# Will this change to a Trainium2 kernel pass its check?

The kernel runs 3 model parts in a row (tinyllama, hgrn, minicpm2) on the 8 cores of one Trainium2 chip. It is written with Tile and Bass and kept as a source tree under src/, which a build step joins into one file. The check builds it, runs it in the instruction-level simulator with the race detector on, and compares the outputs with a reference. The source before the change passes.

## The change

~~~diff
--- a/src/hgrn/plan.py
+++ b/src/hgrn/plan.py
@@ -8,10 +8,10 @@
     ("keep", 768, "gatesA", "gatesB", 4), ("leave", 768, "gatesA", "gatesB", 2), ("feed", 768, "gatesA", "gatesB", 4),
     ("lift2", 768, "gatesA", "gatesB", 2), ("side2", 384, "gatesA", "gatesB", 4), ("trail", 768, "gatesA", "gatesB", 4),
     ("z", 384, "gatesA", "mix", 4), ("z_full", 3072, "upB", "proj2B"), ("z_half", 3456, "upB", "proj2B"),
-    ("xn2", 1536, "downB", "proj3", 2), ("xg2", 768, "downB", "mix", 2), ("xg2_allA", 6144, "gatesA", "proj3"), ("xg2_allB", 6144, "up2", "proj3"),
+    ("xn2", 1536, "downB", "proj3", 2), ("xg2", 768, "downB", "mix", 2), ("xg2_allA", 6144, "upB", "proj3"), ("xg2_allB", 6144, "gatesB", "proj3"),
     ("row4", 768, "mid", "proj3", 2), ("hid2", 1536, "mid", "proj3", 3),
-    ("part2", 6144, "up2", "up3", 2), ("recv2A", 6144, "up2", "proj3"), ("recv2T", 768, "up2", "proj3"), ("recv2D", 5376, "scores", "proj3"),
-    ("y1", 1536, "up2", "fin3"), ("x3", 100, "tail", "up3"), ("x3_all", 832, "up2", "qkv3"),
+    ("part2", 6144, "up2", "up3", 2), ("recv2A", 6144, "gatesB", "proj3"), ("recv2T", 768, "gatesB", "proj3"), ("recv2D", 5376, "tail", "proj3"),
+    ("y1", 1536, "up2", "fin3"), ("x3", 100, "tail", "up3"), ("x3_all", 832, "gatesB", "qkv3"),
 ]
 def rows_192(name):
     def fill(ins, t):
@@ -24,9 +24,9 @@
 LOADS = [
     Load("wg2", "upA", "gatesB", by_ktiles(KT, 640, 4, lambda ins: [(0, ins["hgrn_w_f"]), (256, ins["hgrn_w_u"]), (448, ins["hgrn_w_y"])])),
     Load("wp2", "upA", "proj2B", rows_192("hgrn_w_o_own")),
-    Load("wgu2", "upA", "proj3", _gate_up[:1]),
+    Load("wgu2", "upB", "proj3", _gate_up[:1]),
     Load("wgu2_rest", "gatesA", "proj3", _gate_up[1:]),
-    Load("wd2", "upA", "proj3", by_ktiles(4, 1536, 2, lambda ins: [(0, ins["hgrn_w_mdown"])])),
+    Load("wd2", "gatesB", "proj3", by_ktiles(4, 1536, 2, lambda ins: [(0, ins["hgrn_w_mdown"])])),
 ]
 def join_ends(cx):
     for t in cx.stream.arrived["wg2"]:
--- a/src/minicpm2/plan.py
+++ b/src/minicpm2/plan.py
@@ -9,10 +9,10 @@
     ("qz", 1880, "up2", "scores"), ("own3", 48, "up2", "mix"), ("spread3", 48, "mix", "mix"),
     ("p3", 1284, "scores", "mix"), ("pT3", 720, "mix", "mix"), ("p_new", 144, "up2", "mix"),
     ("m4", 768, "mix", "mix"), ("mA", 48, "mix", "fin3"), ("mB", 48, "mix", "fin3"),
-    ("m_full", 384, "scores", "proj3"), ("m_half", 448, "scores", "proj3"),
-    ("xn3", 192, "proj3", "proj3"), ("sq3", 96, "proj3", "proj3"), ("x4", 100, "proj3", "fin3"), ("x4_all", 832, "scores", "fin3"),
+    ("m_full", 384, "tail", "proj3"), ("m_half", 448, "tail", "proj3"),
+    ("xn3", 192, "proj3", "proj3"), ("sq3", 96, "proj3", "proj3"), ("x4", 100, "proj3", "fin3"), ("x4_all", 832, "tail", "fin3"),
     ("h4", KT * 24 * 2, "up3", "up3"), ("side3", 960, "up3", "up3"), ("hid3", 960, "up3", "up3"), ("hidT3", 192, "up3", "up3"),
-    ("part3", 768, "up3", "fin3"), ("y2", 768, "fin3", "fin3"), ("recv3", 6144, "scores", "fin3"),
+    ("part3", 768, "up3", "fin3"), ("y2", 768, "fin3", "fin3"), ("recv3", 6144, "tail", "fin3"),
 ]
 STEP = 6
 def _past(name):
@@ -26,11 +26,11 @@
 def _down(ins, t):
     return [(t[:], ins["minicpm2_w_down"].rearrange("(k p) n -> p k n", p=120))]
 LOADS = [
-    Load("k_past", "upA", "proj2B", _past("minicpm2_k_past")),
+    Load("k_past", "gatesA", "mid", _past("minicpm2_k_past")),
     Load("wq3", "up2", "qkv3", by_ktiles(KT, 320, 12, lambda ins: [(at, ins["minicpm2_w_" + x]) for at, x in ((0, "q"), (192, "k"), (256, "v"))])),
-    Load("v_past", "gatesB", "mix", _past("minicpm2_v_past")),
-    Load("wp3", "upA", "proj3", rows_192("minicpm2_w_o_own")),
-    Load("wgu3", "up2", "up3", by_ktiles(KT, 960, 3, lambda ins: [(0, ins["minicpm2_w_gate"]), (480, ins["minicpm2_w_up"])])),
+    Load("v_past", "up2", "mix", _past("minicpm2_v_past")),
+    Load("wp3", "gatesB", "proj3", rows_192("minicpm2_w_o_own")),
+    Load("wgu3", "tail", "up3", by_ktiles(KT, 960, 3, lambda ins: [(0, ins["minicpm2_w_gate"]), (480, ins["minicpm2_w_up"])])),
     Load("wd3", "tail", "up3", [([120, 4, 1536], _down)]),
 ]
 EXCHANGES = {
--- a/src/minicpm2/qkv.py
+++ b/src/minicpm2/qkv.py
@@ -30,19 +30,20 @@
     yield last
     flat = cx.tile("flat3", [SEQS, 5, 2, 32], F32)
     nc.vector.tensor_scalar(out=flat[:], in0=ps[:].rearrange("t (h s e) -> t h s e", s=2, e=32), scalar1=scale[:], scalar2=None, op0=ALU.mult)
-    nc.vector.tensor_copy(cx["new_v"][:SEQS], flat[:, 4].rearrange("t s e -> t (s e)"))
+    nc.gpsimd.tensor_copy(cx["new_v"][:SEQS], flat[:, 4].rearrange("t s e -> t (s e)"))
     turned = _rotate(cx, flat)
     yield
     _place(cx, turned)
 def _rotate(cx, flat):
     nc, a = cx.nc, cx["angles3"]
-    cos, sin = (a[:, i, :].unsqueeze(1).to_broadcast([SEQS, 4, 32]) for i in range(2))
+    cos, sin = (a[:, i, :].unsqueeze(1).to_broadcast([SEQS, 8, 32]) for i in range(2))
     out = cx.tile("turned3", [SEQS, 4, 2, 32], BF16)
-    straight, crossed = cx.tile("rot3", [SEQS, 2, 4, 32], F32), cx.tile("rot3", [SEQS, 2, 4, 32], F32)
-    for s in range(2):
-        nc.vector.tensor_tensor(out=straight[:, s], in0=flat[:, 0:4, s, :], in1=cos, op=ALU.mult)
-        nc.vector.tensor_tensor(out=crossed[:, s], in0=flat[:, 0:4, 1 - s, :], in1=sin, op=ALU.mult)
-        nc.vector.tensor_tensor(out=out[:, :, s, :], in0=straight[:, s], in1=crossed[:, s], op=ALU.add if s else ALU.subtract)
+    heads = flat[:, 0:4].rearrange("t h s e -> t (h s) e")
+    straight, crossed = cx.tile("rot3", [SEQS, 4, 2, 32], F32), cx.tile("rot3", [SEQS, 4, 2, 32], F32)
+    nc.vector.tensor_tensor(out=straight[:].rearrange("t h s e -> t (h s) e"), in0=heads, in1=cos, op=ALU.mult)
+    nc.vector.tensor_tensor(out=crossed[:].rearrange("t h s e -> t (h s) e"), in0=heads, in1=sin, op=ALU.mult)
+    nc.vector.tensor_tensor(out=out[:, :, 0], in0=straight[:, :, 0], in1=crossed[:, :, 1], op=ALU.subtract)
+    nc.vector.tensor_tensor(out=out[:, :, 1], in0=straight[:, :, 1], in1=crossed[:, :, 0], op=ALU.add)
     return out
 def _place(cx, turned):
     nc, kT, qz = cx.nc, cx["kT3"], cx["qz"]
--- a/src/schedule.py
+++ b/src/schedule.py
@@ -12,8 +12,8 @@
 BUFFERS = consts.BUFFERS + p1.BUFFERS + p2.BUFFERS + p3.BUFFERS + [b for load in LOADS for b in load.buffers()]
 EXCHANGES = p1.EXCHANGES | p2.EXCHANGES | p3.EXCHANGES
 GROUPS = (
-    ("mixA", "mixB", "xg1A", "xg1B"), ("part1A",), ("y0gA",), ("zA",), ("part1B", "xg2A"), ("y0gB",), ("zB",),
-    ("xg2B", "part2A", "part2T", "x3", "y0A", "y0B"), ("m", "part2D", "y1A", "x4", "y1B", "y2"),
+    ("mixA", "mixB", "xg1A", "xg1B"), ("part1A", "y0gA"), ("zA", "part1B", "xg2A", "y0gB"),
+    ("zB", "xg2B", "part2A", "part2T", "x3"), ("y0A", "y0B", "m", "part2D", "y1A", "x4", "y1B", "y2"),
 )
 ORDERED = {getattr(mybir.EngineType, e) for e in ("PE", "Activation", "DVE", "Pool", "SP")}
 ANY = tuple(range(7))
@@ -48,7 +48,7 @@
     go(project1.run(cx, A, 0), project1.run(cx, B, 1))
     up, scale = mlp1.up_by_rows(cx, A), mlp1.row(cx, A)
     cx.stream.hold(some(up, 1))
-    cx.stream.feed("wd1", "wg2", "wp2", "k_past")
+    cx.stream.feed("wd1", "wg2", "wp2")
     some(up, 6)
     some(scale, 1)
     some(up, 3)
@@ -70,8 +70,9 @@
     some(up, 1)
     go(summed)
     cx.stream.hold(some(up, 1))
-    cx.stream.feed("wgu2", "wd2", "wp3")
+    cx.stream.feed("wgu2")
     go(up)
+    cx.stream.feed("k_past")
     cx.stream.feed("wgu2_rest", count=1)
     p2.join_ends(cx)
     go(gates.run(cx, A, (0, 1, 2, 3, 4)), scan.run(cx, A))
@@ -82,7 +83,7 @@
     go(projected)
     turning = cache.turn(cx, lambda: cx.spare)
     cx.spare = (2, 3)
-    some(turning, 6)
+    go(turning)
     summed, up, scale = finish1.reduce(cx, B, 6), mlp2.up(cx, A, A, (0, 1, 4, 5), early=True), mlp2.row(cx, A)
     some(summed, 1)
     some(scale, 1)
@@ -91,23 +92,19 @@
     some(up, 1)
     gated = gates.run(cx, B, (0, 1, 2, 3, 4))
     cx.stream.hold(some(gated, 1))
-    cx.stream.feed("v_past")
+    cx.stream.feed("wd2", "wp3")
     go(gated, scan.run(cx, B))
     qkv3.prepare(cx)
     down, projected = mlp2.down(cx, A, ANY), project2.run(cx, B, 6)
     some(up, 1)
     go(up)
     cx.stream.hold(some(down, 1))
-    cx.stream.feed("wq3")
-    cx.stream.feed("wgu3", count=2)
+    cx.stream.feed("v_past", "wq3")
     some(down, 5)
     some(projected, 1)
-    cx.spare = (2, 3)
-    some(turning, 3)
-    go(projected, down, turning)
+    go(projected, down)
     tail, scale = mlp2.up(cx, TAIL, B, ANY, early=True), mlp2.row(cx, B)
-    cx.stream.hold(some(tail, 1))
-    cx.stream.feed("wgu3", "wd3")
+    some(tail, 1)
     go(scale, tail, mlp2.down(cx, TAIL, ANY))
 def minicpm2(cx):
     body = (unit for stage in (mlp2.up(cx, BODY, B, (0, 1, 2)), mlp2.down(cx, BODY, (0, 1, 2))) for unit in stage)
@@ -116,7 +113,8 @@
     go(finish2.reduce(cx, TAIL, B, 6))
     some(body, 1)
     asking = qkv3.run(cx)
-    some(asking, 1)
+    cx.stream.hold(some(asking, 1))
+    cx.stream.feed("wgu3", "wd3")
     some(body, 1)
     go(asking, finish1.store(cx, A, 6))
     scored = scores.run(cx)
--- a/src/tinyllama/plan.py
+++ b/src/tinyllama/plan.py
@@ -12,8 +12,8 @@
     ("mixT", 768, "attn", "upA", 2), ("mix_all", 6144, "in", "proj", 2),
     ("xn1", 1536, "proj", "mid", 2), ("xg1", 768, "proj", "upB", 2), ("xg1_allA", 6144, "in", "upA"), ("xg1_allB", 6144, "in", "upB"),
     ("row2", 768, "upA", "upB", 2), ("hid1A", 2304, "upA", "upB"), ("hid1B", 2304, "upA", "downB"),
-    ("part1", 6144, "upA", "gatesB"), ("recv1A", 6144, "proj", "upB"), ("recv1B", 6144, "gatesA", "mid"),
-    ("y0", 768, "upB", "mix", 2), ("y0g", 768, "upB", "tail", 2), ("y0g_all", 6144, "upA", "gatesB"),
+    ("part1", 6144, "upA", "gatesB"), ("recv1A", 6144, "proj", "upB"), ("recv1B", 6144, "upB", "mid"),
+    ("y0", 768, "upB", "mix", 2), ("y0g", 768, "upB", "tail", 2), ("y0g_allA", 6144, "upA", "gatesA"), ("y0g_allB", 6144, "upB", "gatesB"),
 ]
 def _p_major(name, chunk):
     def piece(k):
~~~

## Review

The diff splits y0g_all into y0g_allA and y0g_allB in src/tinyllama/plan.py and merges entries of GROUPS in src/schedule.py. Which lines of src read y0g_all, GROUPS, EXCHANGES, BUFFERS or the stream's hold and feed, and does any of them use the old name?

~~~text
$ grep -rnE 'y0g|GROUPS|EXCHANGES|BUFFERS|def hold|def feed|\.arrived|_all\b|_all"|_all[AB]' src
src/minicpm2/mlp.py:7:    h, scale = gained(cx, cx["x4_all"], "minicpm2_g_m", "h4")
src/minicpm2/project.py:21:    cx.exchange.send_words("x4", cx["x4_all"], x4)
src/minicpm2/plan.py:5:BUFFERS = [
src/minicpm2/plan.py:13:    ("xn3", 192, "proj3", "proj3"), ("sq3", 96, "proj3", "proj3"), ("x4", 100, "proj3", "fin3"), ("x4_all", 832, "scores", "fin3"),
src/minicpm2/plan.py:25:    return cx.stream.arrived[name][b // STEP][:, b % STEP, k * 64 : k * 64 + 64]
src/minicpm2/plan.py:36:EXCHANGES = {
src/minicpm2/plan.py:38:    "x4": [("x4_all", "", [128, 8, 50], BF16)],
src/minicpm2/finish.py:4:    nc, x = cx.nc, cx["x4_all"]
src/minicpm2/qkv.py:26:    h, scale = gained(cx, cx["x3_all"], "minicpm2_g_a", "h3")
src/schedule.py:12:BUFFERS = consts.BUFFERS + p1.BUFFERS + p2.BUFFERS + p3.BUFFERS + [b for load in LOADS for b in load.buffers()]
src/schedule.py:13:EXCHANGES = p1.EXCHANGES | p2.EXCHANGES | p3.EXCHANGES
src/schedule.py:14:GROUPS = (
src/schedule.py:15:    ("mixA", "mixB", "xg1A", "xg1B"), ("part1A",), ("y0gA",), ("zA",), ("part1B", "xg2A"), ("y0gB",), ("zB",),
src/schedule.py:21:    places = arena.solve(BUFFERS)
src/schedule.py:41:    cx.exchange = Exchange(cx, [[(name, EXCHANGES[name]) for name in group] for group in GROUPS])
src/common/stream.py:19:        self.arrived = {load.name: [] for load in loads}
src/common/stream.py:21:    def feed(self, *names, count=None):
src/common/stream.py:23:            todo = self.loads[name].pieces[len(self.arrived[name]) :]
src/common/stream.py:26:    def hold(self, instruction):
src/common/stream.py:31:        tile = cx.tile(f"{name}.{len(self.arrived[name])}", shape, BF16)
src/common/stream.py:43:        self.arrived[name].append(tile)
src/common/stream.py:45:        for tile in [tile for load in (name, *more) for tile in self.arrived[load]]:
src/common/consts.py:4:BUFFERS = [
src/common/consts.py:16:    ("sums_all", 768, FIRST, "proj3", 4),
src/common/exchange.py:4:GROUPS = [list(range(8))]
src/common/exchange.py:23:        self.opening = cx.tc.collective(replica_groups=GROUPS, shared_outs=landing, sems=slots, stream=f"group{self.at % 2}")
src/common/residual.py:16:    every = cx[name + "_all" + chunk.name]
src/common/residual.py:25:    cx.exchange.send(name + chunk.name, [(cx["sums_all" + name + chunk.name][:], sums[:], "R p f -> S (R p) f")])
src/tinyllama/inputs.py:33:    raw, wkv = cx.stream.arrived["wkv_raw"][0], cx.tile("wkv", [128, KT, 128], BF16)
src/tinyllama/mlp.py:20:    x, n = cx["xg1_all" + chunk.name], chunk.n
src/tinyllama/mlp.py:36:    x, n = cx["xg1_all" + chunk.name], chunk.n
src/tinyllama/project.py:5:    nc, mix, own, n = cx.nc, cx["mix_all" + chunk.name], cx["x_own"], chunk.n
src/tinyllama/plan.py:5:BUFFERS = [
src/tinyllama/plan.py:12:    ("mixT", 768, "attn", "upA", 2), ("mix_all", 6144, "in", "proj", 2),
src/tinyllama/plan.py:13:    ("xn1", 1536, "proj", "mid", 2), ("xg1", 768, "proj", "upB", 2), ("xg1_allA", 6144, "in", "upA"), ("xg1_allB", 6144, "in", "upB"),
src/tinyllama/plan.py:16:    ("y0", 768, "upB", "mix", 2), ("y0g", 768, "upB", "tail", 2), ("y0g_all", 6144, "upA", "gatesB"),
src/tinyllama/plan.py:39:    t = cx.stream.arrived["wgu1"][piece]
src/tinyllama/plan.py:44:        "mix": [("mix_all", c.name, every, BF16)],
src/tinyllama/plan.py:45:        "xg1": [("xg1_all", c.name, every, BF16), ("sums_all", "xg1" + c.name, [8, c.n], F32)],
src/tinyllama/plan.py:47:        "y0g": [("y0g_all", c.name, every, BF16), ("sums_all", "y0g" + c.name, [8, c.n], F32)],
(57 lines in all)
~~~

The grep showed residual.py:16 and plan.py:47 forming names as y0g_all plus the chunk name, so these two accept the split; its output was cut at 40 of 57 lines. schedule.py:41 passes each entry of GROUPS to Exchange. How does src/common/exchange.py open a group, allot semaphores and close it?

~~~text
$ cat -n src/common/exchange.py | sed -n '1,60p'
1	from concourse import mybir
2	from concourse.replica_groups import get_cc_xor_peer_info
3	from src.common.ctx import F32
4	GROUPS = [list(range(8))]
5	ARMS = 256
6	FROM_ALL = "recv3"
7	DRAM = "dram"
8	SLOTS = 64
9	ROWS = "R p f -> S p R f"
10	class Exchange:
11	    def __init__(self, cx, groups):
12	        self.cx, self.groups, self.at, self.todo, self.unread = cx, groups, -1, [], {}
13	        self._open_next()
14	    def _open_next(self):
15	        self.at += 1
16	        if self.at == len(self.groups):
17	            return
18	        cx, group = self.cx, self.groups[self.at]
19	        self.todo = [name for name, _ in group]
20	        self._settle()
21	        landing = [self._landing(*tile) for _, tiles in group for tile in tiles]
22	        slots = SLOTS if self.at == 0 else 2 * len(landing)
23	        self.opening = cx.tc.collective(replica_groups=GROUPS, shared_outs=landing, sems=slots, stream=f"group{self.at % 2}")
24	        self.cc = self.opening.__enter__()
25	        self.free = list(self.cc.sems)
26	    def _landing(self, buffer, chunk, shape, dtype):
27	        cx = self.cx
28	        if buffer != DRAM:
29	            tile = cx.tile(buffer, shape, dtype, chunk)
30	            if buffer == FROM_ALL:
31	                cx.nc.gpsimd.memset(tile[:], 0.0)
32	            return tile[:]
33	        cx.live[DRAM + chunk] = cx.nc.dram_tensor(f"landing_{chunk}", list(shape), dtype)
34	        return cx[DRAM + chunk][:, :, :]
35	    def _sent(self, name):
36	        assert self.todo.pop(0) == name, name
37	        if not self.todo:
38	            self.opening.__exit__(None, None, None)
39	            self._open_next()
40	    def _settle(self, loose=2):
41	        for key in list(self.unread)[: max(len(self.unread) - loose, 0)]:
42	            cc, slot, count, sources = self.unread.pop(key)
43	            cc.wait_inc(slot, count, acquire_for_writing=sources, block_collective=True)
44	    def finish(self):
45	        self._settle(0)
46	    def send(self, name, parts, form="repeat", last=True):
47	        assert self.todo[0] == name, (self.todo, name)
48	        self._settle(3)
49	        cc, arrived, read = self.cc, self.free.pop(), self.free.pop()
50	        total = 0
51	        for dst, src, pattern in parts:
52	            total += cc.remote_dma_broadcast_einops(dst, src, remote_sem=arrived, local_sem=read, **{form: pattern})
53	        cc.wait_inc(arrived, total, acquire=[dst for dst, _, _ in parts])
54	        count = len(parts) * self.cx.nc.gpsimd.remote_dma_broadcast_local_sem_inc
55	        self.unread[name, last] = (cc, read, count, [src for _, src, _ in parts])
56	        if last:
57	            self._sent(name)
58	    def send_192(self, name, full, half, sent_full, sent_half):
59	        self.send(name, [(full, sent_full, ROWS), (half[0:64, 1:9], sent_half, ROWS), (half[64:128, 0:8], sent_half, ROWS)])
60	    def send_words(self, name, dst, src):
~~~

exchange.py:14-39 allocates every landing tile of a group when the previous group's last name is sent, memsets recv3 there, and gives later groups twice as many semaphores as landings; lines 41-55 defer read waits. From the GROUPS and feed hunks: what order of stages and sends does src/schedule.py have, and at which point is each group opened?

~~~text
$ cat -n src/schedule.py | sed -n '1,80p'
1	from concourse import bass, mybir
2	from src.common import arena, consts, matmul, vectors
3	from src.common.chunks import A, B, BODY, TAIL
4	from src.common.ctx import BF16, F32, Ctx
5	from src.common.exchange import Exchange
6	from src.common.stream import Stream
7	from src.common.weave import run as go, some
8	from src.tinyllama import plan as p1, inputs, qkv as qkv1, attention, project as project1, mlp as mlp1, finish as finish1
9	from src.hgrn import plan as p2, gates, scan, project as project2, mlp as mlp2, finish as finish2
10	from src.minicpm2 import plan as p3, cache, qkv as qkv3, scores, mix, project as project3, mlp as mlp3, finish as finish3
11	LOADS = p1.LOADS + p2.LOADS + p3.LOADS
12	BUFFERS = consts.BUFFERS + p1.BUFFERS + p2.BUFFERS + p3.BUFFERS + [b for load in LOADS for b in load.buffers()]
13	EXCHANGES = p1.EXCHANGES | p2.EXCHANGES | p3.EXCHANGES
14	GROUPS = (
15	    ("mixA", "mixB", "xg1A", "xg1B"), ("part1A",), ("y0gA",), ("zA",), ("part1B", "xg2A"), ("y0gB",), ("zB",),
16	    ("xg2B", "part2A", "part2T", "x3", "y0A", "y0B"), ("m", "part2D", "y1A", "x4", "y1B", "y2"),
17	)
18	ORDERED = {getattr(mybir.EngineType, e) for e in ("PE", "Activation", "DVE", "Pool", "SP")}
19	ANY = tuple(range(7))
20	def run(tc, ins, outs):
21	    places = arena.solve(BUFFERS)
22	    with tc.tile_pool(name="arena", bufs=1) as sbuf, tc.psum_pool(name="banks", bufs=1) as psum:
23	        cx = Ctx(tc, dict(ins), outs, sbuf, psum, places)
24	        owned = bass.ds((cx.pid % 6) * 256, 256)
25	        for name in ("hgrn_w_o", "minicpm2_w_o"):
26	            cx.ins[name + "_own"] = cx.ins[name][:, owned]
27	        cx.stream = Stream(cx, LOADS)
28	        with tc.manual_schedule(engines=ORDERED):
29	            start(cx)
30	            hgrn(cx, tinyllama(cx))
31	            minicpm2(cx)
32	            cx.exchange.finish()
33	def start(cx):
34	    consts.warm(cx)
35	    consts.identity(cx, "ident", BF16)
36	    consts.identity(cx, "ident32", F32)
37	    inputs.load(cx)
38	    inputs.load_small(cx)
39	    vectors.load(cx)
40	    cx.stream.feed("wo1", "wgu1")
41	    cx.exchange = Exchange(cx, [[(name, EXCHANGES[name]) for name in group] for group in GROUPS])
42	def tinyllama(cx):
43	    qkv1.run(cx)
44	    consts.build(cx)
45	    attention.run(cx, {1: lambda: attention.send(cx, A), 2: lambda: attention.send(cx, B)})
46	    vectors.turn(cx)
47	    gates.prepare(cx)
48	    go(project1.run(cx, A, 0), project1.run(cx, B, 1))
49	    up, scale = mlp1.up_by_rows(cx, A), mlp1.row(cx, A)
50	    cx.stream.hold(some(up, 1))
51	    cx.stream.feed("wd1", "wg2", "wp2", "k_past")
52	    some(up, 6)
53	    some(scale, 1)
54	    some(up, 3)
55	    go(scale)
56	    some(up, 4)
57	    scale, down = mlp1.row(cx, B), mlp1.down(cx, A, ANY)
58	    some(scale, 1)
59	    go(up)
60	    up = mlp1.up(cx, B, early=True)
61	    some(up, 1)
62	    go(scale)
63	    some(up, 1)
64	    go(down)
65	    return up
66	def hgrn(cx, up):
67	    summed = finish1.reduce(cx, A, 6)
68	    some(up, 2)
69	    some(summed, 1)
70	    some(up, 1)
71	    go(summed)
72	    cx.stream.hold(some(up, 1))
73	    cx.stream.feed("wgu2", "wd2", "wp3")
74	    go(up)
75	    cx.stream.feed("wgu2_rest", count=1)
76	    p2.join_ends(cx)
77	    go(gates.run(cx, A, (0, 1, 2, 3, 4)), scan.run(cx, A))
78	    down, projected = mlp1.down(cx, B, ANY), project2.run(cx, A, 6)
79	    go(down)
80	    cx.stream.hold(some(projected, 1))
~~~

exchange.py:14-39 ties landing allocation to the previous group's last send, and the diff's schedule hunks run on past line 80. In which order do the last stages of src/schedule.py run, and where do proj3, up3 and fin3 lie relative to the moved feeds of wgu3 and wd3?

~~~text
$ cat -n src/schedule.py | sed -n '81,150p'
81	    cx.stream.feed("wgu2_rest")
82	    go(projected)
83	    turning = cache.turn(cx, lambda: cx.spare)
84	    cx.spare = (2, 3)
85	    some(turning, 6)
86	    summed, up, scale = finish1.reduce(cx, B, 6), mlp2.up(cx, A, A, (0, 1, 4, 5), early=True), mlp2.row(cx, A)
87	    some(summed, 1)
88	    some(scale, 1)
89	    some(up, 1)
90	    go(summed, scale)
91	    some(up, 1)
92	    gated = gates.run(cx, B, (0, 1, 2, 3, 4))
93	    cx.stream.hold(some(gated, 1))
94	    cx.stream.feed("v_past")
95	    go(gated, scan.run(cx, B))
96	    qkv3.prepare(cx)
97	    down, projected = mlp2.down(cx, A, ANY), project2.run(cx, B, 6)
98	    some(up, 1)
99	    go(up)
100	    cx.stream.hold(some(down, 1))
101	    cx.stream.feed("wq3")
102	    cx.stream.feed("wgu3", count=2)
103	    some(down, 5)
104	    some(projected, 1)
105	    cx.spare = (2, 3)
106	    some(turning, 3)
107	    go(projected, down, turning)
108	    tail, scale = mlp2.up(cx, TAIL, B, ANY, early=True), mlp2.row(cx, B)
109	    cx.stream.hold(some(tail, 1))
110	    cx.stream.feed("wgu3", "wd3")
111	    go(scale, tail, mlp2.down(cx, TAIL, ANY))
112	def minicpm2(cx):
113	    body = (unit for stage in (mlp2.up(cx, BODY, B, (0, 1, 2)), mlp2.down(cx, BODY, (0, 1, 2))) for unit in stage)
114	    go(finish2.reduce(cx, A, A, 6))
115	    some(body, 1)
116	    go(finish2.reduce(cx, TAIL, B, 6))
117	    some(body, 1)
118	    asking = qkv3.run(cx)
119	    some(asking, 1)
120	    some(body, 1)
121	    go(asking, finish1.store(cx, A, 6))
122	    scored = scores.run(cx)
123	    some(scored, 1)
124	    some(body, 1)
125	    go(scored, finish1.store(cx, B, 6))
126	    go(mix.run(cx))
127	    go(body, finish2.store(cx, A, 2))
128	    go(project3.run(cx))
129	    go(finish2.reduce(cx, BODY, B, 2))
130	    matmul.keep_warm(cx, 5120, 3)
131	    up = mlp3.up(cx)
132	    some(up, 1)
133	    go(finish2.store(cx, B, 0), up, mlp3.down(cx), finish3.run(cx))
~~~

schedule.py:83-107 turns the cache in three parts and lines 118-121 run qkv3; the diff makes cache.turn run whole at line 85 and feeds wgu3 and wd3 after the first unit of qkv3. How does src/common/arena.py place BUFFERS by phase?

~~~text
$ cat -n src/common/arena.py | sed -n '1,60p'
1	import random
2	from src.common.timeline import STAGE
3	LIMIT = 207 * 1024
4	ALIGN = 32
5	TRIES = 2000
6	def solve(buffers):
7	    rows = []
8	    for name, size, first, last, *slots in buffers:
9	        step, slots = -(-size // ALIGN) * ALIGN, slots[0] if slots else 1
10	        rows.append((step * slots, name, STAGE[first], STAGE[last], step, slots))
11	    assert len({r[1] for r in rows}) == len(rows), "two buffers share a name"
12	    tops = []
13	    for seed in range(TRIES):
14	        shuffle = random.Random(seed)
15	        weight = {r[1]: r[0] * (r[3] - r[2] + 2) * shuffle.uniform(0.4, 1.0) for r in rows}
16	        places, top = _place(sorted(rows, key=lambda r: (-weight[r[1]], r[1])))
17	        if top <= LIMIT:
18	            return places
19	        tops.append(top)
20	    raise AssertionError(f"no room: {min(tops)}; needed by stage {_needed(rows)}")
21	def _place(rows):
22	    placed, places = [], {}
23	    for total, name, first, last, step, slots in rows:
24	        at = 0
25	        for low, high in sorted((o, o + t) for o, t, f, l in placed if f <= last and first <= l):
26	            if at + total <= low:
27	                break
28	            at = max(at, high)
29	        placed.append((at, total, first, last))
30	        places[name] = (at, step, slots)
31	    return places, max(o + t for o, t, _, _ in placed)
32	def _needed(rows):
33	    return {stage: sum(r[0] for r in rows if r[2] <= n <= r[3]) for stage, n in STAGE.items()}
~~~

The diff moves feed and hold calls, and schedule.py:27 builds Stream from LOADS with the feeds at lines 40 to 110. How does src/common/stream.py choose the DMA queue, take the held instruction, allocate each piece's tile and order its completion for readers?

~~~text
$ cat -n src/common/stream.py | sed -n '1,60p'
1	from concourse import mybir
2	from src.common.ctx import BF16
3	RING = 3
4	class Load:
5	    def __init__(self, name, first, last, pieces):
6	        self.name, self.first, self.last, self.pieces = name, first, last, pieces
7	    def buffers(self):
8	        out = []
9	        for i, (shape, *_) in enumerate(self.pieces):
10	            size = 2
11	            for n in shape[1:]:
12	                size *= n
13	            out.append((f"{self.name}.{i}", size, self.first, self.last))
14	        return out
15	class Stream:
16	    def __init__(self, cx, loads):
17	        self.cx, self.turn, self.gate = cx, 0, None
18	        self.loads = {load.name: load for load in loads}
19	        self.arrived = {load.name: [] for load in loads}
20	        self.ring = [cx.tc.alloc_semaphore(f"weights{i}") for i in range(RING)]
21	    def feed(self, *names, count=None):
22	        for name in names:
23	            todo = self.loads[name].pieces[len(self.arrived[name]) :]
24	            for shape, fill, *prepare in todo[:count]:
25	                self._start(name, shape, fill, *prepare)
26	    def hold(self, instruction):
27	        self.gate = instruction
28	    def _start(self, name, shape, fill, prepare=None):
29	        cx, semaphore = self.cx, self.ring[self.turn % RING]
30	        self.turn += 1
31	        tile = cx.tile(f"{name}.{len(self.arrived[name])}", shape, BF16)
32	        parts = fill(cx.ins, tile)
33	        if prepare is not None:
34	            prepare(cx.nc, tile)
35	        with cx.tc.tile_critical(name="load", done={(semaphore, 16 * len(parts)): [tile]}):
36	            section = cx.tc.active_crit_inst
37	            for dst, src in parts:
38	                cx.nc.sync.dma_start(out=dst, in_=src).then_inc(semaphore, 16)
39	        if self.gate is not None:
40	            how = mybir.DependencyInfo(mybir.DependencyClass.Sync, mybir.DependencyReason.DATA)
41	            cx.tc.add_manual_dep(section, self.gate.ins.name, how, reason="weights held for an exchange")
42	            self.gate = None
43	        self.arrived[name].append(tile)
44	    def ktile(self, name, k, *more):
45	        for tile in [tile for load in (name, *more) for tile in self.arrived[load]]:
46	            if k < tile.shape[1]:
47	                return tile[:, k, :]
48	            k -= tile.shape[1]
49	        raise IndexError((name, k))
50	def by_ktiles(count, columns, chunk, parts):
51	    def piece(k, n):
52	        def fill(ins, t):
53	            out = []
54	            for at, src in parts(ins):
55	                src = src.rearrange("(kt p) n -> p kt n", p=128)[:, k : k + n]
56	                out.append((t[:, :, at : at + src.shape[2]], src))
57	            return out
58	        return [128, n, columns], fill
59	    return [piece(k, min(chunk, count - k)) for k in range(0, count, chunk)]
~~~

exchange.py:29 and stream.py:31 as printed call cx.tile with a buffer name, and schedule.py:23 gives Ctx the solved places. How does src/common/ctx.py turn a name into a tile?

~~~text
$ cat -n src/common/ctx.py | sed -n '1,60p'
1	from concourse import mybir
2	BF16, F32, I32 = mybir.dt.bfloat16, mybir.dt.float32, mybir.dt.int32
3	ALU, ACT = mybir.AluOpType, mybir.ActivationFunctionType
4	BANK = 2048
5	class Ctx:
6	    def __init__(self, tc, ins, outs, sbuf, psum, places):
7	        self.tc, self.nc, self.ins, self.outs = tc, tc.nc, ins, outs
8	        self.sbuf, self.psum, self.places = sbuf, psum, places
9	        self.live, self.turns = {}, {}
10	        self.pid = self.nc.sync.partition_id()
11	    def tile(self, name, shape, dtype, chunk=""):
12	        place = name + chunk if name + chunk in self.places else name
13	        offset, step, slots = self.places[place]
14	        turn = self.turns.get(place, 0)
15	        self.turns[place] = turn + 1
16	        size = 2 if dtype == BF16 else 4
17	        for n in shape[1:]:
18	            size *= n
19	        assert size <= step, f"{name}: {size} bytes in a buffer of {step}"
20	        t = self.sbuf.tile(list(shape), dtype, offset=offset + (turn % slots) * step, name=f"{name}{turn}")
21	        self.live[name + chunk] = t
22	        return t
23	    def __getitem__(self, name):
24	        return self.live[name]
25	    def bank(self, shape, dtype, ring):
26	        turn = self.turns.get(ring, 0)
27	        self.turns[ring] = turn + 1
28	        return self.psum.tile(list(shape), dtype, offset=ring[turn % len(ring)] * BANK, name=f"bank{ring[turn % len(ring)]}")
~~~

ctx.py:11-21 places by name and rotates slots; arena.py:25 shares bytes only between buffers with disjoint stages; stream.py:29 reuses three semaphores. Open: early landings and feeds over live bytes, DRAM landings merged into one group (exchange.py:33), ring semaphores, semaphore count, blocked openings, PSUM banks of turning. What are the stages, DRAM landings and sends in src?

~~~text
$ grep -rnE 'STAGE|"upA"[^)]*"upB"[^)]*"gatesA"[^)]*"tail"|DRAM|dram|exchange\.(send|send_192|send_words|finish)\(|spare|last=|new_v|^    "(m|x3|y|part|z|xg)[0-9a-z]*"|^        "(y|part|z|xg|mix)[0-9A-Z]*"' src
src/minicpm2/mix.py:6:    nc, p, new_v = cx.nc, cx["p3"], cx["new_v"]
src/minicpm2/mix.py:24:                weights, values = (pT[:, k], past(cx, "v_past", b, k)) if k < BLOCKS else (p_new, new_v[:])
src/minicpm2/mix.py:39:    cx.exchange.send_192("m", cx["m_full"], cx["m_half"], mA[:], mB[:])
src/minicpm2/project.py:21:    cx.exchange.send_words("x4", cx["x4_all"], x4)
src/minicpm2/plan.py:8:    ("rot3", 1024, "qkv3", "qkv3", 3), ("turned3", 512, "qkv3", "qkv3"), ("new_v", 128, "up2", "mix"),
src/minicpm2/plan.py:37:    "m": [("m_full", "", [128, 8, SEQS], BF16), ("m_half", "", [128, 9, SEQS], BF16)],
src/minicpm2/plan.py:39:    "y2": [("recv3", "", [128, 8, 384], BF16)],
src/minicpm2/qkv.py:10:    for name, n in (("new_v", 64), ("p_new", ROWS)):
src/minicpm2/qkv.py:33:    nc.vector.tensor_copy(cx["new_v"][:SEQS], flat[:, 4].rearrange("t s e -> t (s e)"))
src/schedule.py:32:            cx.exchange.finish()
src/schedule.py:83:    turning = cache.turn(cx, lambda: cx.spare)
src/schedule.py:84:    cx.spare = (2, 3)
src/schedule.py:105:    cx.spare = (2, 3)
src/common/arena.py:2:from src.common.timeline import STAGE
src/common/arena.py:10:        rows.append((step * slots, name, STAGE[first], STAGE[last], step, slots))
src/common/arena.py:33:    return {stage: sum(r[0] for r in rows if r[2] <= n <= r[3]) for stage, n in STAGE.items()}
src/common/matmul.py:2:def accumulate(cx, targets, ktiles, first=True, last=True):
src/common/exchange.py:7:DRAM = "dram"
src/common/exchange.py:28:        if buffer != DRAM:
src/common/exchange.py:33:        cx.live[DRAM + chunk] = cx.nc.dram_tensor(f"landing_{chunk}", list(shape), dtype)
src/common/exchange.py:34:        return cx[DRAM + chunk][:, :, :]
src/common/exchange.py:46:    def send(self, name, parts, form="repeat", last=True):
src/common/timeline.py:7:    "mid",
src/common/timeline.py:15:STAGE = {name: n for n, name in enumerate(NAMES)}
src/common/residual.py:4:from src.common.exchange import DRAM, ROWS
src/common/residual.py:17:    cx.exchange.send(name + chunk.name, [(every[:], sent[:].rearrange("p m t -> p (m t)"), ROWS)], last=False)
src/common/residual.py:25:    cx.exchange.send(name + chunk.name, [(cx["sums_all" + name + chunk.name][:], sums[:], "R p f -> S (R p) f")])
src/common/residual.py:35:    every = cx[DRAM + name + chunk.name]
src/tinyllama/mlp.py:59:    cx.exchange.send("part1" + chunk.name, [(recv[:], part[:].rearrange("p s m t -> p s (m t)"), "R p S f -> S p R f")], form="rearrange")
src/tinyllama/plan.py:44:        "mix": [("mix_all", c.name, every, BF16)],
src/tinyllama/plan.py:45:        "xg1": [("xg1_all", c.name, every, BF16), ("sums_all", "xg1" + c.name, [8, c.n], F32)],
src/tinyllama/plan.py:46:        "part1": [("recv1", c.name, every, BF16)],
src/tinyllama/plan.py:48:        "y0": [("dram", "y0" + c.name, [8, c.n // c.groups, c.groups * 256], BF16)],
src/tinyllama/attention.py:59:    cx.exchange.send("mix" + chunk.name, [(cx["mix_all" + chunk.name][:], mixT[:].rearrange("p m t -> p (m t)"), ROWS)])
src/hgrn/mlp.py:32:    cx.exchange.send("part2" + part.name, [(recv[:], out[:].rearrange("p s m t -> p s (m t)"), "R p S f -> S p R f")], form="rearrange")
src/hgrn/plan.py:37:        "z": [("z_full", c.name, [128, 8, c.n], BF16), ("z_half", c.name, [128, 9, c.n], BF16)],
src/hgrn/plan.py:38:        "xg2": [("xg2_all", c.name, every, BF16), ("sums_all", "xg2" + c.name, [8, c.n], F32)],
src/hgrn/plan.py:39:        "y1": [("dram", "y1" + c.name, [8, c.n // c.groups, c.groups * 256], BF16)],
src/hgrn/finish.py:19:    cx.exchange.send_words("x3", cx["x3_all"], x3)
src/hgrn/scan.py:15:    cx.exchange.send_192("z" + chunk.name, cx["z_full" + chunk.name], cx["z_half" + chunk.name], sent[0][:], sent[1][:])
~~~

plan.py:48 and hgrn/plan.py:39 name landings "y0A" and "y1A" apart, closing the DRAM name question; timeline.py:15 numbers NAMES without showing the order. Shortened y0g_allA ends in gatesA, and k_past ends in mid; exchange.py:46-55 keeps unread sources. Which order do NAMES have, and which lines read y0g_all, k_past, sums or landings of x3 and recv2?

~~~text
$ grep -rnE '^    "[A-Za-z0-9]+",|^NAMES|y0g_all"|"y0g"|"k_past"|"sums"|"recv2"|"recv2|cx\["(x3_all|z_|recv1)|"xg2_all|"sums[A-Za-z0-9_]*",|"part2"|"kT3"|FIRST|\["(in|proj|mix|up3)' src
src/minicpm2/plan.py:6:    ("kT3", PAIRS * 642 * 2, "mid", "scores"),
src/minicpm2/plan.py:29:    Load("k_past", "upA", "proj2B", _past("minicpm2_k_past")),
src/minicpm2/cache.py:7:    kT = cx.tile("kT3", [128, PAIRS, 642], BF16)
src/minicpm2/cache.py:11:            blocks = [(k * 128, past(cx, "k_past", 2 * j + two, k)) for k in range(BLOCKS)]
src/minicpm2/scores.py:5:    nc, kT, qz = cx.nc, cx["kT3"], cx["qz"]
src/minicpm2/qkv.py:26:    h, scale = gained(cx, cx["x3_all"], "minicpm2_g_a", "h3")
src/minicpm2/qkv.py:48:    nc, kT, qz = cx.nc, cx["kT3"], cx["qz"]
src/schedule.py:51:    cx.stream.feed("wd1", "wg2", "wp2", "k_past")
src/common/consts.py:2:from src.common.timeline import FIRST, LAST
src/common/consts.py:5:    ("ident", 256, FIRST, LAST),
src/common/consts.py:6:    ("ident32", 512, FIRST, LAST),
src/common/consts.py:7:    ("ones32", 512, FIRST, LAST),
src/common/consts.py:8:    ("ones", 2, FIRST, LAST),
src/common/consts.py:9:    ("warm", 1024, FIRST, LAST),
src/common/consts.py:10:    ("turn", 256, FIRST, "attn"),
src/common/consts.py:11:    ("mask", 256, FIRST, "attn"),
src/common/consts.py:12:    ("vec_rows", 256, FIRST, "proj"),
src/common/consts.py:13:    ("vec", 34 * 4, FIRST, LAST),
src/common/consts.py:14:    ("tiny", 64, FIRST, LAST, 48),
src/common/consts.py:15:    ("sums", 768, "proj", "proj3", 3),
src/common/consts.py:16:    ("sums_all", 768, FIRST, "proj3", 4),
src/common/timeline.py:1:NAMES = (
src/common/timeline.py:2:    "in", "qkv", "attn", "proj",
src/common/timeline.py:3:    "upA",
src/common/timeline.py:4:    "upB",
src/common/timeline.py:5:    "gatesA",
src/common/timeline.py:6:    "downB",
src/common/timeline.py:7:    "mid",
src/common/timeline.py:8:    "gatesB",
src/common/timeline.py:9:    "up2",
src/common/timeline.py:10:    "proj2B",
src/common/timeline.py:11:    "tail",
src/common/timeline.py:12:    "qkv3", "scores", "mix", "proj3",
src/common/timeline.py:13:    "up3", "fin3",
src/common/timeline.py:16:FIRST, LAST = NAMES[0], NAMES[-1]
src/common/residual.py:23:    sums = cx.tile("sums", [1, n], F32)
src/tinyllama/inputs.py:46:    sums = cx["sums1"] if t else cx.tile("sums1", [128, TT], F32)
src/tinyllama/mlp.py:58:    recv = cx["recv1" + chunk.name]
src/tinyllama/project.py:5:    nc, mix, own, n = cx.nc, cx["mix_all" + chunk.name], cx["x_own"], chunk.n
src/tinyllama/plan.py:7:    ("sums1", 12, "in", "qkv"), ("gain1", 32, "in", "qkv"), ("wkv", 4096, "in", "qkv"),
(64 lines in all)
~~~

NAMES runs in, qkv, attn, proj, upA, upB, gatesA, downB, mid, gatesB, up2, proj2B, tail, qkv3 onwards; hgrn readers of y0g_all were cut off and stay open. stream.py:29-30 reuses a semaphore every third piece fed and exchange.py:23 reopens two streams. What do the library pages say of tile_critical's done counts and of collective streams?

~~~text
$ grep -rnE 'tile_critical|acquire_for_writing|block_collective|shared_outs|done=\{|same semaphore|one stream|`stream`' docs
(library or docs, not printed)
~~~

The grep pointed to docs/trainium-docs/programming-models/02-tile.md, lines 86-87, 118-140 and 329; 329 asks that a wait_inc be traced after the core's own sends of the set it counts, and ahead of the next collective with the same replica_groups and stream or one that gets the same semaphore. Still open: readers of y0g_allA after gatesA, and room under LIMIT at tail, where recv3, recv2D, m_full, m_half and x4_all arrive earlier. Which readers and which buffers with sizes and stages does src hold?

~~~text
$ grep -rnE '^    \("[^)]*\), \("|^    Load\(|_all" ?\+|"y0g_|^_gate_up|^(KT|PAIRS|SEQS|BLOCKS|ROWS)\b.*=|^    return \[\(\[|^ +return \[128' src
src/minicpm2/config.py:4:KT, OWNERS, PAIRS, BLOCKS = 12, 6, 12, 5
src/minicpm2/config.py:6:ROWS = SEQS * GROUP
src/minicpm2/plan.py:7:    ("h3", KT * 24 * 2, "qkv3", "qkv3"), ("flat3", 1280, "qkv3", "qkv3"), ("angles3", 128, "up2", "qkv3"),
src/minicpm2/plan.py:8:    ("rot3", 1024, "qkv3", "qkv3", 3), ("turned3", 512, "qkv3", "qkv3"), ("new_v", 128, "up2", "mix"),
src/minicpm2/plan.py:9:    ("qz", 1880, "up2", "scores"), ("own3", 48, "up2", "mix"), ("spread3", 48, "mix", "mix"),
src/minicpm2/plan.py:10:    ("p3", 1284, "scores", "mix"), ("pT3", 720, "mix", "mix"), ("p_new", 144, "up2", "mix"),
src/minicpm2/plan.py:11:    ("m4", 768, "mix", "mix"), ("mA", 48, "mix", "fin3"), ("mB", 48, "mix", "fin3"),
src/minicpm2/plan.py:12:    ("m_full", 384, "scores", "proj3"), ("m_half", 448, "scores", "proj3"),
src/minicpm2/plan.py:13:    ("xn3", 192, "proj3", "proj3"), ("sq3", 96, "proj3", "proj3"), ("x4", 100, "proj3", "fin3"), ("x4_all", 832, "scores", "fin3"),
src/minicpm2/plan.py:14:    ("h4", KT * 24 * 2, "up3", "up3"), ("side3", 960, "up3", "up3"), ("hid3", 960, "up3", "up3"), ("hidT3", 192, "up3", "up3"),
src/minicpm2/plan.py:15:    ("part3", 768, "up3", "fin3"), ("y2", 768, "fin3", "fin3"), ("recv3", 6144, "scores", "fin3"),
src/minicpm2/plan.py:22:        return [128, STEP, BLOCKS * 64], fill
src/minicpm2/plan.py:29:    Load("k_past", "upA", "proj2B", _past("minicpm2_k_past")),
src/minicpm2/plan.py:30:    Load("wq3", "up2", "qkv3", by_ktiles(KT, 320, 12, lambda ins: [(at, ins["minicpm2_w_" + x]) for at, x in ((0, "q"), (192, "k"), (256, "v"))])),
src/minicpm2/plan.py:31:    Load("v_past", "gatesB", "mix", _past("minicpm2_v_past")),
src/minicpm2/plan.py:32:    Load("wp3", "upA", "proj3", rows_192("minicpm2_w_o_own")),
src/minicpm2/plan.py:33:    Load("wgu3", "up2", "up3", by_ktiles(KT, 960, 3, lambda ins: [(0, ins["minicpm2_w_gate"]), (480, ins["minicpm2_w_up"])])),
src/minicpm2/plan.py:34:    Load("wd3", "tail", "up3", [([120, 4, 1536], _down)]),
src/schedule.py:15:    ("mixA", "mixB", "xg1A", "xg1B"), ("part1A",), ("y0gA",), ("zA",), ("part1B", "xg2A"), ("y0gB",), ("zB",),
src/schedule.py:16:    ("xg2B", "part2A", "part2T", "x3", "y0A", "y0B"), ("m", "part2D", "y1A", "x4", "y1B", "y2"),
src/common/stream.py:58:        return [128, n, columns], fill
src/common/vectors.py:3:ROWS = {
src/common/exchange.py:9:ROWS = "R p f -> S p R f"
src/common/residual.py:16:    every = cx[name + "_all" + chunk.name]
src/common/residual.py:25:    cx.exchange.send(name + chunk.name, [(cx["sums_all" + name + chunk.name][:], sums[:], "R p f -> S (R p) f")])
src/tinyllama/config.py:3:KT, TT = D // 128, TOKENS // 128
src/tinyllama/mlp.py:20:    x, n = cx["xg1_all" + chunk.name], chunk.n
src/tinyllama/mlp.py:36:    x, n = cx["xg1_all" + chunk.name], chunk.n
src/tinyllama/project.py:5:    nc, mix, own, n = cx.nc, cx["mix_all" + chunk.name], cx["x_own"], chunk.n
src/tinyllama/plan.py:6:    ("x", 4096, "in", "qkv", 3), ("x_own", 1536, "in", "proj"), ("junk", 4096, "in", "qkv"), ("h1", 12288, "in", "qkv"),
src/tinyllama/plan.py:7:    ("sums1", 12, "in", "qkv"), ("gain1", 32, "in", "qkv"), ("wkv", 4096, "in", "qkv"),
src/tinyllama/plan.py:8:    ("angles", 768, "in", "qkv", 2), ("turned", 1536, "qkv", "attn", 2), ("row1", 1536, "qkv", "qkv"),
src/tinyllama/plan.py:9:    ("raw_kv", 768, "qkv", "attn"), ("raw_q", 1536, "qkv", "attn"), ("rot", 1024, "attn", "attn", 6),
src/tinyllama/plan.py:10:    ("qT", 1536, "qkv", "attn"), ("kT", 768, "qkv", "attn"), ("v", 384, "qkv", "attn"),
src/tinyllama/plan.py:11:    ("p", 768, "attn", "attn", 7), ("pT", 768, "attn", "attn", 5),
src/tinyllama/plan.py:12:    ("mixT", 768, "attn", "upA", 2), ("mix_all", 6144, "in", "proj", 2),
src/tinyllama/plan.py:13:    ("xn1", 1536, "proj", "mid", 2), ("xg1", 768, "proj", "upB", 2), ("xg1_allA", 6144, "in", "upA"), ("xg1_allB", 6144, "in", "upB"),
src/tinyllama/plan.py:14:    ("row2", 768, "upA", "upB", 2), ("hid1A", 2304, "upA", "upB"), ("hid1B", 2304, "upA", "downB"),
src/tinyllama/plan.py:15:    ("part1", 6144, "upA", "gatesB"), ("recv1A", 6144, "proj", "upB"), ("recv1B", 6144, "gatesA", "mid"),
src/tinyllama/plan.py:16:    ("y0", 768, "upB", "mix", 2), ("y0g", 768, "upB", "tail", 2), ("y0g_all", 6144, "upA", "gatesB"),
(65 lines in all)
~~~

The list was cut at 40 of 65, so hgrn readers remain unseen; the printed plans show k_past pieces of 3840 bytes and old proj2B holding k_past, z_full and z_half, which leave tail free of them. Open: which lines read y0g_all and xg2_all, and does qkv3.run yield an instruction first, for stream.py:39-41?

~~~text
$ grep -rnE '"(y0g|xg2)_all|y0g_all|"y0g"|yield last|def some|def gained|return last|_past\(name|range\(OWNERS|range\(SEQS|"xg2"|def (reduce|store)|residual\.|z_(full|half)" ?\+|y0g_all" ?\+' src
src/minicpm2/plan.py:18:def _past(name):
src/minicpm2/qkv.py:16:def gained(cx, gathered, gain, name):
src/minicpm2/qkv.py:30:    yield last
src/common/weave.py:5:def some(stage, units):
src/common/residual.py:5:def reduce_received(cx, received, residual, out, ring):
src/common/residual.py:26:def store(cx, name, cols, chunk, out, owners, ring):
src/tinyllama/mlp.py:32:        yield last
src/tinyllama/mlp.py:46:        yield last
src/tinyllama/project.py:15:    yield last
src/tinyllama/project.py:16:    residual.send_sums(cx, chunk, "xg1")
src/tinyllama/project.py:23:    residual.gather_with_gain(cx, chunk, ps[:], gain, name)
src/tinyllama/plan.py:16:    ("y0", 768, "upB", "mix", 2), ("y0g", 768, "upB", "tail", 2), ("y0g_all", 6144, "upA", "gatesB"),
src/tinyllama/plan.py:47:        "y0g": [("y0g_all", c.name, every, BF16), ("sums_all", "y0g" + c.name, [8, c.n], F32)],
src/tinyllama/finish.py:3:def reduce(cx, chunk, bank):
src/tinyllama/finish.py:6:    residual.reduce_received(cx, cx["recv1" + chunk.name], cx["xn1" + chunk.name][:], y[:], (bank,))
src/tinyllama/finish.py:7:    residual.gather_with_gain(cx, chunk, y[:], "hgrn_g_a", "y0g")
src/tinyllama/finish.py:8:    sq = cx.tile("sq", [128, 2, n], BF16, "y0g" + chunk.name)
src/tinyllama/finish.py:11:    residual.send_sums(cx, chunk, "y0g")
src/tinyllama/finish.py:13:def store(cx, chunk, bank):
src/tinyllama/finish.py:14:    residual.store(cx, "y0", cx["y0" + chunk.name], chunk, cx.outs[0], 8, (bank,))
src/hgrn/gates.py:9:    x, n = cx["y0g_all" + chunk.name], chunk.n
src/hgrn/gates.py:23:        yield last
src/hgrn/mlp.py:8:    x = cx["xg2_all" + whole.name]
src/hgrn/mlp.py:17:            yield last
src/hgrn/mlp.py:24:    for s in range(OWNERS):
src/hgrn/project.py:11:    last = matmul.accumulate(cx, targets, ktiles(cx["z_full" + chunk.name], cx["z_half" + chunk.name]), first=False)
src/hgrn/project.py:12:    send(cx, chunk, ps, "hgrn_g_m", "xg2", "xn2")
src/hgrn/project.py:13:    yield last
src/hgrn/project.py:14:    residual.send_sums(cx, chunk, "xg2")
src/hgrn/plan.py:11:    ("xn2", 1536, "downB", "proj3", 2), ("xg2", 768, "downB", "mix", 2), ("xg2_allA", 6144, "gatesA", "proj3"), ("xg2_allB", 6144, "up2", "proj3"),
src/hgrn/plan.py:38:        "xg2": [("xg2_all", c.name, every, BF16), ("sums_all", "xg2" + c.name, [8, c.n], F32)],
src/hgrn/finish.py:5:def reduce(cx, part, whole, bank):
src/hgrn/finish.py:8:    residual.reduce_received(cx, cx["recv2" + part.name], old, y[:, :, part.lo : part.lo + part.n], (bank,))
src/hgrn/finish.py:20:def store(cx, chunk, bank):
src/hgrn/finish.py:21:    residual.store(cx, "y1", cx["y1"][:, :, chunk.lo : chunk.lo + chunk.n], chunk, cx.outs[1], OWNERS, (bank,))
src/hgrn/scan.py:15:    cx.exchange.send_192("z" + chunk.name, cx["z_full" + chunk.name], cx["z_half" + chunk.name], sent[0][:], sent[1][:])
~~~

gates.py:9 is the printed reader of y0g_all and takes the copy of its own chunk, so y0g_allA ending in gatesA agrees with schedule.py:77; qkv.py:30 yields last, though whether a unit precedes it was not shown. Closed: DRAM names, stages, send order. Open: exact arena packing and tile_critical's ring counts. Does the changed kernel pass?

## Verdict

1. The change merges exchange groups, opens landings earlier, moves loads, turns the cache in one go and rewrites the rotation.
2. Bytes: arena.py:25 shares bytes between disjoint stages. y0gA's send (schedule.py:71) opens upB landings after mlp1.up A; y0gB's (line 90) opens gatesB landings after turning, whose k_past now ends in mid; x3's (line 116) opens tail landings. gates.py:9 reads y0g_all by chunk, so copy A may end in gatesA.
3. Sources: exchange.py:20 and 40-43 leave two unread sends at an opening. Each merged group makes at least three, so both belong to the group just closed, on the other stream, which meets the stream part of 02-tile.md:329. part1A is settled before part1B; part2A is settled at the opening after x3.
4. Semaphores: twice the landings gives 6, 14, 14, 18; the sends of groups 1 to 3 need 6, 12, 12. Send order is unchanged, so exchange.py:36 and 47 hold.
5. DRAM landings are named y0A and y1A (plan.py:48, hgrn/plan.py:39), so one group may hold both.
6. Rotation: straight minus crossed of the other half, then plus, gives the same values; new_v moves to Pool, ordered by Tile.
7. Open: ring semaphores (stream.py:29) and exact packing. Loads already share three semaphores, and k_past, z_full and z_half leave before tail, so both likely hold. The landings weigh most and come out ordered.

Forecast: passes.

## The check

~~~text
tile_stack_tinyllama_hgrn_minicpm2.py: 41 modules, 1384 lines
Relative error of output 0 in the simulator: 4.647e-03
Relative error of output 1 in the simulator: 6.338e-03
Relative error of output 2 in the simulator: 6.592e-03
1 passed
~~~

## What the pass rests on

The check passed with the landings opened early. The y0gA send opens the group that lands y0g_allB, before gates.run on A reads y0g_allA, so the separate buffers look decisive. How does src now write that plan line, and which lines of src name y0g_all?

~~~text
$ grep -rnE y0g_all src
src/tinyllama/plan.py:16:    ("y0", 768, "upB", "mix", 2), ("y0g", 768, "upB", "tail", 2), ("y0g_allA", 6144, "upA", "gatesA"), ("y0g_allB", 6144, "upB", "gatesB"),
src/tinyllama/plan.py:47:        "y0g": [("y0g_all", c.name, every, BF16), ("sums_all", "y0g" + c.name, [8, c.n], F32)],
src/hgrn/gates.py:9:    x, n = cx["y0g_all" + chunk.name], chunk.n
~~~

ctx.py:20 passes an explicit offset to the pool's tile call, so a second tile on the same bytes depends on how Tile frees the first. Where do the pages say when a tile's slot is released?

~~~text
$ grep -rnE 'offset=|overlap|released|release_inst|tile slot|deadlock|traced order' docs/trainium-docs/programming-models/02-tile.md
(library or docs, not printed)
~~~

gates.py:9 was printed as the reader of y0g_all with the chunk name. What else do lines 1 to 45 of src/hgrn/gates.py do with that tile, and on which engines, after the y0gA send has opened the next group?

~~~text
$ cat -n src/hgrn/gates.py | sed -n '1,45p'
1	from src.common import glu, matmul, norm, vectors
2	from src.common.ctx import ACT, ALU, BF16, F32
3	from src.hgrn.config import D, KT, OWNERS
4	COLUMNS = {"f0": 0, "u0": 256, "f1u1": 128, "y0": 448, "y1": 512}
5	def prepare(cx):
6	    half = cx.tile("half_bias", [128, 2], F32)
7	    cx.nc.vector.tensor_scalar(out=half[:], in0=vectors.columns(cx, "hgrn_b_f", 2), scalar1=1.5, scalar2=0.5, op0=ALU.add, op1=ALU.mult)
8	def run(cx, chunk, banks):
9	    x, n = cx["y0g_all" + chunk.name], chunk.n
10	    ktiles = [(k, x[:, k // 2, (k % 2) * n : (k % 2) * n + n]) for k in range(KT)]
11	    ps, keeps = {}, []
12	    scale = norm.gathered_row(cx, cx["sums_ally0g" + chunk.name][:OWNERS], chunk.groups, D, "row3", (7,), chunk.name)
13	    for (name, at), bank in zip(COLUMNS.items(), banks):
14	        ps[name] = cx.bank([128, n], F32, (bank,))
15	        last = matmul.accumulate(cx, [(ps[name][:], lambda k: cx.stream.ktile("wg2", k)[:, at : at + 128])], ktiles)
16	        if name == "f0":
17	            next(scale)
18	        if name == "f1u1":
19	            next(scale)
20	            row = cx["row3" + chunk.name]
21	            keeps.append(_keep_and_feed(cx, 0, ps["f0"][:], ps["u0"][:], row))
22	            keeps.append(_keep_and_feed(cx, 1, ps[name][0:64], ps[name][64:128], row))
23	        yield last
24	    sides = [cx.tile("side2", [rows, n], BF16) for rows in (128, 64)]
25	    glu.silu_scaled(cx, ps["y0"][:], row[:], sides[0][:])
26	    glu.silu_scaled(cx, ps["y1"][64:128], row[64:128], sides[1][:])
27	    cx.live["channels" + chunk.name] = [(*keep, side) for keep, side in zip(keeps, sides)]
28	def _keep_and_feed(cx, n, f, u, row):
29	    nc, (rows, tokens) = cx.nc, f.shape
30	    shape = [rows, tokens]
31	    pre, tanh = cx.tile("gate_pre", shape, F32), cx.tile("gate_tanh", shape, F32)
32	    nc.vector.tensor_tensor(out=pre[:], in0=f, in1=row[:rows], op=ALU.mult)
33	    nc.scalar.activation(out=tanh[:], in_=pre[:], func=ACT.Tanh, scale=0.5, bias=cx["half_bias"][:rows, n : n + 1])
34	    lift, feed = cx.tile("lift2", shape, F32), cx.tile("feed", shape, F32)
35	    at = u.start_partition()
36	    nc.vector.tensor_tensor(out=lift[:], in0=u, in1=row[at : at + rows], op=ALU.mult)
37	    keep, leave = cx.tile("keep", shape, F32), cx.tile("leave", shape, F32)
38	    nc.vector.tensor_scalar(out=leave[:], in0=tanh[:], scalar1=-0.5, scalar2=0.5, op0=ALU.mult, op1=ALU.add)
39	    nc.vector.tensor_scalar(out=keep[:], in0=tanh[:], scalar1=0.5, scalar2=0.5, op0=ALU.mult, op1=ALU.add)
40	    nc.vector.scalar_tensor_tensor(out=feed[:], in0=lift[:], scalar=vectors.column(cx, "hgrn_b_u", n)[:rows], in1=leave[:], op0=ALU.add, op1=ALU.mult)
41	    return keep, feed
~~~

Line 48 of the Tile page says of tiles placed with offset= that the first write of one waits for the last use of those written earlier on its bytes; gates.py:9-15 reads y0g_all by matmul. A wait through Pool order alone may merely delay. The single-slot z_full and z_half of A and B lie in adjacent groups; how does the library acquire shared_outs, and may two of them overlap?

~~~text
$ grep -rnE shared_outs lib/concourse/tile.py
(library or docs, not printed)
~~~

The grep pointed to lib/concourse/tile.py, with the opening of a collective at lines 2329 to 2528. It did not show whether shared landings may overlap. What does the opening code do with its landings: one ready section that lists them as written, a check on overlap, or neither?

~~~text
$ cat -n lib/concourse/tile.py | sed -n '2425,2504p'
(library or docs, not printed)
~~~

Lines 2429 and 2480-2488 of lib/concourse/tile.py show that, except on HBM pairs, the first Pool signal releases all landings together; no overlap check was seen in the lines read. It thus uses z_full of A and B at once if both lie in one group, though ctx.py:20 gives them one slot. Does moving zB one group earlier stop the kernel?

The group boundary between y0gB and zB in GROUPS guards the single slot of z_full and z_half, which A and B share. exchange.py:21-24 allocates all landings of a group and opens it with one Pool signal. With zB beside zA, that signal needs the B tiles, whose slot frees only after the last use of the A tiles, in src/hgrn/project.py:11. That read waits for the zA send, which follows the signal. The tile slot and the signal should wait on each other while Tile schedules.

~~~diff
--- a/src/schedule.py
+++ b/src/schedule.py
@@ -12,8 +12,8 @@
 BUFFERS = consts.BUFFERS + p1.BUFFERS + p2.BUFFERS + p3.BUFFERS + [b for load in LOADS for b in load.buffers()]
 EXCHANGES = p1.EXCHANGES | p2.EXCHANGES | p3.EXCHANGES
 GROUPS = (
-    ("mixA", "mixB", "xg1A", "xg1B"), ("part1A", "y0gA"), ("zA", "part1B", "xg2A", "y0gB"),
-    ("zB", "xg2B", "part2A", "part2T", "x3"), ("y0A", "y0B", "m", "part2D", "y1A", "x4", "y1B", "y2"),
+    ("mixA", "mixB", "xg1A", "xg1B"), ("part1A", "y0gA"), ("zA", "part1B", "xg2A", "y0gB", "zB"),
+    ("xg2B", "part2A", "part2T", "x3"), ("y0A", "y0B", "m", "part2D", "y1A", "x4", "y1B", "y2"),
 )
 ORDERED = {getattr(mybir.EngineType, e) for e in ("PE", "Activation", "DVE", "Pool", "SP")}
 ANY = tuple(range(7))
~~~

deadlock: Tile's scheduler should stop at the build, before any core runs, with a message on a tile slot of z_full or z_half that waits for the release of the A tile on the same bytes.

~~~text
tile_stack_tinyllama_hgrn_minicpm2.py: 41 modules, 1384 lines
E   concourse.bass_interp.DeadlockException: Deadlock detected!
E   Tile z_full1_1476 (needed by I-1478, InstRemoteDMABroadcastHostgenTriggerAnt from src/common/exchange.py:24) is waiting for a slot of tag 'offset=127552 bytes=3072 bufs=1 align_bytes=32' of pool 'arena' (bufs=1); all of that tag's slots are held by z_full0_1469.
E   Tile z_half1_1477 (needed by I-1478, InstRemoteDMABroadcastHostgenTriggerAnt from src/common/exchange.py:24) is waiting for a slot of tag 'offset=149440 bytes=3456 bufs=1 align_bytes=32' of pool 'arena' (bufs=1); all of that tag's slots are held by z_half0_1470.
E   If the tiles on a line above must be live at the same time, raise bufs= for their tag or give some of them another tag.
E   If tiles on the same bytes must be live at the same time, give one of them other bytes, for example with offset= or a larger ring window.
Core 0 deadlocked waiting for tile slot z_full1_1476 (space=SB, bytes=393216, tag=Some("offset=127552 bytes=3072 bufs=1 align_bytes=32_arena_95")) in I-1478
Core 0 deadlocked waiting for tile slot z_half1_1477 (space=SB, bytes=442368, tag=Some("offset=149440 bytes=3456 bufs=1 align_bytes=32_arena_95")) in I-1478
(cores stuck: [0]; every core's waits and its program are in check.log)
1 failed
~~~

## Why

In src/schedule.py the changed GROUPS keep zA and zB in different groups. z_full and z_half have one slot each for both chunks (src/hgrn/plan.py), and src/common/exchange.py:21-24 allocates all landings of a group when it opens. The group with zB opens on the y0gB send (printed line 90), traced after go(projected) at printed line 82, whose stage reads the A tiles (src/hgrn/project.py:11). With zB moved beside zA, Tile's scheduler deadlocked at the build: z_full1 and z_half1 waited for slots held by z_full0 and z_half0. The runs do not isolate the moved loads, the split of y0g_all, the packing or the semaphore counts.

In these runs, the single slots of z_full and z_half held when zB's group opened after the stage that reads A's tiles, and failed when zA and zB were in one group.

Read before the verdict: src/common/exchange.py:1-60, src/schedule.py:1-80, src/schedule.py:81-150, src/common/arena.py:1-60, src/common/stream.py:1-60, src/common/ctx.py:1-60.
